# Will this change to a Trainium2 kernel pass its check?

The kernel runs 3 model parts in a row (bertb, ebf, cerebras) on the 8 cores of one Trainium2 chip. It is written with Tile and Bass and kept as a source tree under src/, which a build step joins into one file. The check builds it, runs it in the instruction-level simulator with the race detector on, and compares the outputs with a reference. The source before the change passes.

## The change

~~~diff
--- a/src/bertb/ffn.py
+++ b/src/bertb/ffn.py
@@ -15,9 +15,8 @@
     for name in ("recv", "x1T", "hidT"):
         k.nc.gpsimd.memset(k.t[name][:, :, LOC:], 0.0).then_inc(k.s.pool, 1)
     return n._replace(pool=n.pool + 4)
-def project(k, n):
+def residual(k):
     nc, s, t = k.nc, k.s, k.t
-    wo = [k.u[f"bertb_wo{h}"] for h in range(2)]
     nc.tensor.wait_ge(s.first["own"], 64)
     nc.tensor.wait_ge(s.first["rows0"], 32)
     nc.tensor.wait_ge(s.att["mx"], 2 * 16)
@@ -27,9 +26,12 @@
             part = slice(384 * b, 384 * b + 384)
             accumulate(nc, ps, [(t["ident"][0:rows, 0:m], t["own"][0:rows, i, part])], stop=False)
             accumulate(nc, ps, [(t["ones"][:, 0:m], t["rows0"][:, B_O + 384 * b : B_O + 384 * b + 384])], start=False, stop=False)
+def project(k, n):
+    nc, s, t = k.nc, k.s, k.t
+    wo = [k.u[f"bertb_wo{h}"] for h in range(2)]
     for w in wo:
         stream.arrived(nc.tensor, s, w)
-    warm(k, 1, 12)
+    warm(k, 5, 10)
     nc.tensor.wait_ge(s.rx["mix0a"], 16)
     nc.tensor.wait_ge(s.rx["mix0b"], 16)
     nc.tensor.wait_ge(s.pool, n.pool)
--- a/src/bertb/plan.py
+++ b/src/bertb/plan.py
@@ -41,7 +41,7 @@
         ("tmp1", [120, D], F32, 29952),
     ]
     return A.table(arena, A.WORK, A.END, first + over_xs + ffn)
-PE_PROJECT, PE_VEC, PE_ATTEND, PE_OUT, PE_NORM, PE_UP, PE_DOWN, PE_END = 0, 16, 19, 22, 24, 28, 52, 57
+PE_PROJECT, PE_ATTEND, PE_VEC, PE_OUT, PE_NORM, PE_UP, PE_DOWN, PE_END = 0, 16, 19, 22, 24, 28, 52, 57
 ATT = {"sc": 32, "mx": 32, "nm": 16, "rw": 16, "rc": 5, "st": 50, "ex": 50, "av": 50, "mv": 5}
 B_KQV, B_O, B_DOWN = 0, 576, 1344
 def units(ins):
--- /dev/null
+++ b/src/cerebras/fold.py
@@ -0,0 +1,47 @@
+from src.cerebras.plan import B_V
+from src.common import stream
+from src.common.mm import accumulate, cols
+from src.common.types import ALU
+from src.common.vec import column
+def bias_column(k, n):
+    b = column("cerebras_b_a")
+    k.nc.vector.tensor_copy(k.t["ba2"][:], k.t["vec"][:, b : b + 12]).then_inc(k.s.dve, 1)
+    return n._replace(dve=n.dve + 1)
+def keys_queries(k, n, bank):
+    nc, s, t = k.nc, k.s, k.t
+    nc.tensor.wait_ge(s.dve, n.dve)
+    for j, name in enumerate("qk"):
+        w = k.u[f"cerebras_{name}"]
+        stream.arrived(nc.tensor, s, w)
+        for a in range(2):
+            ps = k.arena.bank(bank, 128, 1, 2 * j + a)
+            op = accumulate(nc, ps, [(w.tensor[:, c, 128 * a : 128 * a + 128], t["ba2"][:, c : c + 1]) for c in range(12)])
+    op.then_inc(s.pe, 1)
+    nc.vector.wait_ge(s.pe, n.pe + 1)
+    bias = t["vec"][:, column("cerebras_b_q") : column("cerebras_b_k") + 2]
+    nc.vector.tensor_tensor(t["bqk2"][:], k.arena.bank(bank, 128, 4), bias, ALU.add).then_inc(s.dve, 1)
+    return n._replace(pe=n.pe + 1, dve=n.dve + 1)
+def values(k, n, bank):
+    nc, s, t = k.nc, k.s, k.t
+    w = k.u["cerebras_v"]
+    stream.arrived(nc.tensor, s, w)
+    row = k.arena.bank(bank, 1, 256)
+    accumulate(nc, row, [(t["ba2"][:, c : c + 1], w.tensor[:, c, :]) for c in range(12)]).then_inc(s.pe, 1)
+    nc.vector.wait_ge(s.first["row2"], 64)
+    nc.vector.wait_ge(s.pe, n.pe + 1)
+    b_v = t["rows2"][0:1, B_V : B_V + 256]
+    nc.vector.tensor_tensor(b_v, row, b_v, ALU.add).then_inc(s.dve, 1)
+    return n._replace(pe=n.pe + 1, dve=n.dve + 1)
+def weights(k, n, names, pe):
+    nc, s = k.nc, k.s
+    gain = cols(k.t["vec"], column("cerebras_g_a"), 12)
+    nc.vector.wait_ge(s.pe, pe)
+    for j, name in enumerate(names):
+        w, dve = k.u[f"cerebras_{name}"].tensor, n.dve + 12 * j
+        for c in range(6):
+            nc.vector.tensor_scalar(w[:, c], w[:, c], gain[c], None, ALU.mult).then_inc(s.dve, 1)
+        for c in range(6):
+            nc.vector.wait_ge(s.dve, dve + c + 1)
+            nc.vector.scalar_tensor_tensor(w[:, c], w[:, c + 6], gain[c + 6], w[:, c], ALU.mult, ALU.add).then_inc(s.dve, 1)
+    return n._replace(dve=n.dve + 12 * len(names))
+
--- a/src/cerebras/plan.py
+++ b/src/cerebras/plan.py
@@ -17,7 +17,9 @@
     return A.table(
         arena, A.WORK, A.END,
         [
-            ("hT", [128, 12, T], BF16, 0),
+            ("hx", [128, 6, T], BF16, 0),
+            ("ba2", [128, 12], BF16, 35488),
+            ("bqk2", [128, 4], F32, 35520),
             ("rows2", [128, 640], BF16, 9632),
             ("kc", [128, 2, T], BF16, 10912),
             ("qa2", [128, T], BF16, 11936),
@@ -50,7 +52,8 @@
         w = ins[f"cerebras_w_{name}"]
         a = w[:, bass.ds(pid % 2 * 256, 128)].rearrange("(k p) n -> p k n", p=128)
         b = w[:, 128:256].rearrange("(k p) n -> p k n", p=128)
-        out.append(Unit(f"cerebras_{name}", [128, 12, 256], [((heads, heads, slice(0, 128)), a), ((heads, heads, slice(128, 256)), b)], PE_PROJECT + 2 * i + 2))
+        parts = [((heads, heads, slice(0, 128)), a), ((heads, heads, slice(128, 256)), b)]
+        out.append(Unit(f"cerebras_{name}", [128, 12, 256], parts, PE_PROJECT + 2 * i + 2))
     rows = lambda name: ins[f"cerebras_w_{name}"][:, :].rearrange("(k p) n -> p k n", p=128)
     out.append(Unit("cerebras_o", [128, 12, COLS], by_chunks(rows("o"), 6), PE_NORM))
     for b in range(2):
--- a/src/cerebras/project.py
+++ b/src/cerebras/project.py
@@ -1,55 +1,42 @@
 from src.cerebras.config import SCALE, T
 from src.cerebras.plan import B_V
-from src.common import stream
 from src.common.mm import accumulate, cols, warm
 from src.common.types import ACT, ALU
-from src.common.vec import column
-def gains(k, n):
-    nc, s, t = k.nc, k.s, k.t
-    gain, bias = cols(t["vec"], column("cerebras_g_a"), 12), cols(t["vec"], column("cerebras_b_a"), 12)
-    nc.vector.wait_ge(s.rx["hand"], 16)
-    nc.scalar.wait_ge(s.rx["hand"], 16)
-    for c in range(12):
-        src = t["hand_all"][:, :, c % 6, :]
-        dst = t["hT"][:, c, :].rearrange("p (r q) -> p r q", r=8)
-        if c % 2:
-            nc.scalar.activation(out=dst, in_=src, func=ACT.Identity, bias=bias[c], scale=gain[c]).then_inc(s.act, 1)
-        else:
-            nc.vector.tensor_scalar(dst, src, gain[c], bias[c], ALU.mult, ALU.add).then_inc(s.dve, 1)
-    return n._replace(dve=n.dve + 6, act=n.act + 6)
-def transposed(k, n, name, bank):
-    nc, s, t = k.nc, k.s, k.t
-    w = k.u[f"cerebras_{name}"]
-    stream.arrived(nc.tensor, s, w)
+def transposed(k, name, bank):
+    w = k.u[f"cerebras_{name}"].tensor
     for a in range(2):
-        accumulate(nc, k.arena.bank(bank + a, 128, T), [(w.tensor[:, c, 128 * a : 128 * a + 128], t["hT"][:, c, :]) for c in range(12)]).then_inc(s.pe, 1)
+        pairs = [(w[:, c, 128 * a : 128 * a + 128], k.t["hand_all"][:, :, c, :]) for c in range(6)]
+        accumulate(k.nc, k.arena.bank(bank + a, 128, T), pairs).then_inc(k.s.pe, 1)
 def emit(k, n):
     nc, s, t = k.nc, k.s, k.t
-    warm(k, 7, 14)
+    bias = cols(t["bqk2"], 0, 4)
     nc.tensor.wait_ge(s.dve, n.dve)
     nc.tensor.wait_ge(s.act, n.act)
-    bk, bq = cols(t["vec"], column("cerebras_b_k"), 2), cols(t["vec"], column("cerebras_b_q"), 2)
-    transposed(k, n, "k", 1)
+    warm(k, 7, 10)
+    nc.tensor.wait_ge(s.rx["hand"], 16)
+    transposed(k, "k", 1)
+    nc.vector.wait_ge(s.rx["hand"], 16)
+    dst = t["hx"][:].rearrange("p c (r q) -> p c r q", r=8)
+    nc.vector.tensor_copy(dst, t["hand_all"][:].rearrange("p r c q -> p c r q")).then_inc(s.dve, 1)
     nc.vector.wait_ge(s.pe, n.pe + 1)
-    nc.vector.tensor_scalar(t["kc"][:, 0, :], k.arena.bank(1, 128, T), bk[0], None, ALU.add).then_inc(s.dve, 1)
+    nc.vector.tensor_scalar(t["kc"][:, 0, :], k.arena.bank(1, 128, T), bias[2], None, ALU.add).then_inc(s.dve, 1)
     nc.scalar.wait_ge(s.pe, n.pe + 2)
-    nc.scalar.activation(out=t["kc"][:, 1, :], in_=k.arena.bank(2, 128, T), func=ACT.Identity, bias=bk[1]).then_inc(s.act, 1)
-    transposed(k, n, "q", 3)
+    nc.scalar.activation(out=t["kc"][:, 1, :], in_=k.arena.bank(2, 128, T), func=ACT.Identity, bias=bias[3]).then_inc(s.act, 1)
+    transposed(k, "q", 3)
     nc.vector.wait_ge(s.pe, n.pe + 4)
-    nc.vector.tensor_scalar(t["qa2"][:], k.arena.bank(3, 128, T), bq[0], SCALE, ALU.add, ALU.mult).then_inc(s.dve, 1)
-    nc.vector.tensor_scalar(t["qb_raw"][:], k.arena.bank(4, 128, T), bq[1], SCALE, ALU.add, ALU.mult).then_inc(s.dve, 1)
-    nc.vector.wait_ge(s.dve, n.dve + 3)
+    nc.vector.tensor_scalar(t["qa2"][:], k.arena.bank(3, 128, T), bias[0], SCALE, ALU.add, ALU.mult).then_inc(s.dve, 1)
+    nc.vector.tensor_scalar(t["qb_raw"][:], k.arena.bank(4, 128, T), bias[1], SCALE, ALU.add, ALU.mult).then_inc(s.dve, 1)
+    nc.vector.wait_ge(s.dve, n.dve + 4)
     nc.vector.tensor_scalar(t["qb2"][:], t["qb_raw"][:, 0:128], t["par"][:, 1:2], None, ALU.mult).then_inc(s.dve, 1)
-    nc.vector.wait_ge(s.dve, n.dve + 4)
+    nc.vector.wait_ge(s.dve, n.dve + 5)
     nc.vector.scalar_tensor_tensor(t["qb2"][:], t["qb_raw"][:, 128:256], t["par"][:, 0:1], t["qb2"][:], ALU.mult, ALU.add).then_inc(s.dve, 1)
+    nc.tensor.wait_ge(s.dve, n.dve + 1)
     w = k.u["cerebras_v"]
-    stream.arrived(nc.tensor, s, w)
-    nc.tensor.wait_ge(s.first["row2"], 64)
     for i in range(2):
         ps = k.arena.bank(5 + i, 128, T)
         accumulate(nc, ps, [(t["ones"][:, 0:128], t["rows2"][:, B_V : B_V + 256])], stop=False)
-        accumulate(nc, ps, [(t["hT"][:, c, 128 * i : 128 * i + 128], w.tensor[:, c, :]) for c in range(12)], start=False).then_inc(s.pe, 1)
+        accumulate(nc, ps, [(t["hx"][:, c, 128 * i : 128 * i + 128], w.tensor[:, c, :]) for c in range(6)], start=False).then_inc(s.pe, 1)
         nc.scalar.wait_ge(s.pe, n.pe + 5 + i)
         nc.scalar.copy(t["vc"][:, i, :], ps).then_inc(s.act, 1)
-    return n._replace(pe=n.pe + 6, dve=n.dve + 5, act=n.act + 3)
+    return n._replace(pe=n.pe + 6, dve=n.dve + 6, act=n.act + 3)
 
--- a/src/ebf/hand.py
+++ b/src/ebf/hand.py
@@ -1,7 +1,7 @@
 from src.common import exchange, norm
-from src.common.mm import halves, warm
+from src.common.mm import halves
 from src.ebf.config import EPS
-def emit(k, n):
+def norm_rows(k, n):
     nc, s, t = k.nc, k.s, k.t
     m, x = 32, t["y1"][0:32, :]
     nc.gpsimd.wait_ge(s.tx, 96)
@@ -12,14 +12,18 @@
     nc.vector.wait_ge(s.act, n.act)
     norm.stats(nc, s, n.dve, n.pool, halves(x), t["stat"], m, 0, EPS, t["par"], shift=False)
     norm.apply(nc, s, n.dve + 3, n.pool + 2, t["xhat3"][:], x, t["stat"], m, 0)
-    warm(k, 1, 8)
-    nc.tensor.wait_ge(s.dve, n.dve + 4)
+    return n._replace(dve=n.dve + 4, pool=n.pool + 2)
+def send(k, n, dve):
+    nc, s, t = k.nc, k.s, k.t
+    m = 32
+    nc.tensor.wait_ge(s.dve, dve)
     for c in range(6):
         op = nc.tensor.transpose(k.arena.bank16(0, 128, m, m * c), t["xhat3"][:, 128 * c : 128 * c + 128], t["ident"][0:m, 0:m])
     op.then_inc(s.pe, 1)
     nc.vector.wait_ge(s.pe, n.pe + 1)
     nc.vector.tensor_copy(t["hand_own"][:].rearrange("p c q -> p (c q)"), k.arena.bank16(0, 128, 6 * m)).then_inc(s.dve, 1)
-    nc.gpsimd.wait_ge(s.dve, n.dve + 5)
-    exchange.gather(k, t["hand_all"][:].rearrange("p r c q -> p r (c q)"), t["hand_own"][:].rearrange("p c q -> p (c q)"), "hand", "R p f -> S p R f")
-    return n._replace(dve=n.dve + 5, pool=n.pool + 2, pe=n.pe + 1)
+    nc.gpsimd.wait_ge(s.dve, n.dve + 1)
+    to, mine = t["hand_all"][:].rearrange("p r c q -> p r (c q)"), t["hand_own"][:].rearrange("p c q -> p (c q)")
+    exchange.gather(k, to, mine, "hand", "R p f -> S p R f")
+    return n._replace(dve=n.dve + 1, pe=n.pe + 1)
 
--- a/src/ebf/mlp.py
+++ b/src/ebf/mlp.py
@@ -1,5 +1,5 @@
 from src.common import norm, stream, transpose
-from src.common.mm import accumulate, cols, halves, pair, warm
+from src.common.mm import accumulate, cols, halves, pair
 from src.common.types import ACT
 from src.common.vec import column
 from src.ebf.config import D, EPS, OWN
@@ -12,8 +12,10 @@
     norm.apply(nc, s, n.dve + 3, n.pool + 2, halves(t["xhat2"][:]), x, t["stat"], OWN, 0)
     nc.scalar.wait_ge(s.dve, n.dve + 4)
     nc.scalar.copy(halves(t["x2"][:]), x).then_inc(s.act, 1)
-    warm(k, 2, 8)
-    nc.tensor.wait_ge(s.dve, n.dve + 4)
+    return n._replace(dve=n.dve + 4, pool=n.pool + 2, act=n.act + 1)
+def turn(k, n, dve):
+    nc, s, t = k.nc, k.s, k.t
+    nc.tensor.wait_ge(s.dve, dve)
     transpose.to_psum(nc, s, k.arena, t["xhat2"], t["ident"], OWN, (0, 1))
     outs = [t["h2T"][:, c, :] for c in range(6)]
     gain, bias = cols(t["vec"], column("ebf_g_m"), 6), cols(t["vec"], column("ebf_b_m"), 6)
@@ -21,11 +23,11 @@
     transpose.out_dve(nc, s, k.arena, outs, gain, bias, OWN, 0)
     nc.scalar.wait_ge(s.pe, n.pe + 2)
     transpose.out_act(nc, s, k.arena, outs, gain, bias, OWN, 1)
-    return n._replace(dve=n.dve + 7, pool=n.pool + 2, act=n.act + 4, pe=n.pe + 2)
-def up(k, n):
+    return n._replace(dve=n.dve + 3, act=n.act + 3, pe=n.pe + 2)
+def up(k, n, dve):
     nc, s, t = k.nc, k.s, k.t
     bias = cols(t["vec"], column("ebf_b_mup"), 12)
-    nc.tensor.wait_ge(s.dve, n.dve)
+    nc.tensor.wait_ge(s.dve, dve)
     nc.tensor.wait_ge(s.act, n.act)
     for h in range(12):
         w = k.u[f"ebf_up{h // 6}"]
--- a/src/ebf/plan.py
+++ b/src/ebf/plan.py
@@ -14,10 +14,10 @@
 PE_PROJECT = PE_ATTEND + 7
 PE_MERGE = PE_PROJECT + 8
 PE_NORM_M = PE_MERGE + 4
-PE_UP = PE_NORM_M + 2
+PE_UP = PE_NORM_M + 3
 PE_DOWN = PE_UP + 12
 PE_HAND = PE_DOWN + 1
-PE_END = PE_HAND + 1
+PE_END = PE_HAND + 2
 B_V, B_MERGE, B_DOWN = 0, 768, 1536
 PB = 1552
 def tensors(arena):
--- a/src/schedule.py
+++ b/src/schedule.py
@@ -2,6 +2,7 @@
 from src.bertb import attend, ffn, load, norms, output, project
 from src.bertb import plan as bertb_plan
 from src.cerebras import attend as cer_attend
+from src.cerebras import fold
 from src.cerebras import load as cer_load
 from src.cerebras import mlp as cer_mlp
 from src.cerebras import out as cer_out
@@ -53,18 +54,19 @@
     n = project.frames(k, n)
     n = project.emit(k, n)
     n = project.half_of_b(k, n)
-    n = vec.transpose(nc, s, n, k.arena, t["vec_rows"], t["ident"], t["vec"], 0)
-    n = taps.gate(k, n)
     n = attend.emit(k, n)
     n = attend.send_a(k, n)
     attend.send_b(k)
     n = ffn.pads(k, n)
     load.late_sync(k)
     ebf_load.rows(k, n.pool)
-    n = taps.merge(k, n)
+    ffn.residual(k)
+    n = vec.transpose(nc, s, n, k.arena, t["vec_rows"], t["ident"], t["vec"], 4)
     n = ffn.project(k, n)
     stream.load(nc, s, [u for u in k.u.values() if bertb_plan.PE_OUT < u.after <= ebf_plan.PE_ATTEND])
     n = norms.norm_a(k, n)
+    n = taps.gate(k, n)
+    n = taps.merge(k, n)
     before_up = n
     ffn.up(k, n)
     n = ffn.down(k, before_up)
@@ -87,18 +89,26 @@
     stream.load(k.nc, k.s, [u for u in k.u.values() if u.after > ebf_plan.PE_ATTEND])
     n = merge.project(k, n)
     n = merge.emit(k, n)
+    n = fold.bias_column(k, n)
     n = mlp.norm_m(k, n)
+    normed = n.dve
+    n = fold.keys_queries(k, n, 3)
+    n = mlp.turn(k, n, normed)
     before_up = n
-    mlp.up(k, n)
-    n = mlp.down(k, before_up)
-    n = hand.emit(k, n)
+    mlp.up(k, n, n.dve)
+    n = fold.weights(k, n, "kq", ebf_plan.PE_NORM_M + 1)
+    n = mlp.down(k, before_up._replace(dve=n.dve))
+    n = hand.norm_rows(k, n)
+    normed = n.dve
+    n = fold.values(k, n, 1)
+    n = hand.send(k, n, normed)
+    n = fold.weights(k, n, "v", ebf_plan.PE_HAND + 1)
     ebf_output.send(k, n)
     exchange.collect(k, "out0", output.SENDS)
     return n
 def cerebras(k, n, pid):
     n = cer_load.masks(k, n)
     cer_load.residual(k, pid)
-    n = cer_project.gains(k, n)
     n = cer_project.emit(k, n)
     n = cer_attend.emit(k, n)
     n = cer_out.emit(k, n)
~~~

## Review

The diff moves vec.transpose, taps.gate and taps.merge later inside the bertb part of src/schedule.py, and threads new fold steps through ebf. From that hunk: what order of steps surrounds those moves, and which counts does each step receive?

~~~text
$ cat -n src/schedule.py | sed -n '28,107p'
28	        pid = nc.sync.partition_id()
29	        units = stream.place(arena, bertb_plan.units(ins) + ebf_plan.units(ins, dram["pbpad"], pid) + cer_plan.units(ins, pid))
30	        k = Kernel(nc, sems.alloc(tc), t, units, arena, ins, dram)
31	        done = {(k.s.done, 1): [dram["y0"][:]], (k.s.done, 2): [dram["y1"][:]], (k.s.done, 3): [t["y2_all0"][:]]}
32	        rest = [x[:] for name, x in t.items() if name != "y2_all0"] + [u.tensor[:] for u in units.values()]
33	        done[k.s.done, 4] = rest + [arena.psum[:]] + [dram[x][:] for x in ("y1_all", "xpad", "pbpad")]
34	        with tc.tile_critical(name="stack", done=done):
35	            n = bertb(k, pid)
36	            n = ebf(k, n, pid)
37	            cerebras(k, n, pid)
38	        store(tc, outs, dram, t)
39	def bertb(k, pid):
40	    nc, s, t = k.nc, k.s, k.t
41	    n = Counts()
42	    consts.load_id(nc, s, t)
43	    load.first_act(k)
44	    load.first_sync(k)
45	    n = consts.emit(nc, s, n, t)
46	    load.first_pool(k)
47	    load.rows_sync(k)
48	    load.own_sync(k, pid)
49	    vec.load(nc, s, k.ins, t["vec_rows"])
50	    cer_load.columns(k, pid)
51	    ebf_load.position_bias(k)
52	    stream.load(nc, s, [u for u in k.u.values() if u.after <= bertb_plan.PE_OUT])
53	    n = project.frames(k, n)
54	    n = project.emit(k, n)
55	    n = project.half_of_b(k, n)
56	    n = vec.transpose(nc, s, n, k.arena, t["vec_rows"], t["ident"], t["vec"], 0)
57	    n = taps.gate(k, n)
58	    n = attend.emit(k, n)
59	    n = attend.send_a(k, n)
60	    attend.send_b(k)
61	    n = ffn.pads(k, n)
62	    load.late_sync(k)
63	    ebf_load.rows(k, n.pool)
64	    n = taps.merge(k, n)
65	    n = ffn.project(k, n)
66	    stream.load(nc, s, [u for u in k.u.values() if bertb_plan.PE_OUT < u.after <= ebf_plan.PE_ATTEND])
67	    n = norms.norm_a(k, n)
68	    before_up = n
69	    ffn.up(k, n)
70	    n = ffn.down(k, before_up)
71	    n = norms.norm_m1(k, n, bertb_plan.PE_END - 1)
72	    return taps.select(k, n)
73	def ebf(k, n, pid):
74	    n = norm_in.emit(k, n)
75	    n = ebf_project.keys(k, n)
76	    n = ebf_project.values(k, n)
77	    ebf_project.send(k, n)
78	    n = norms.norm_m0(k, n, bertb_plan.PE_END)
79	    output.send(k, n)
80	    n = gate.up(k, n)
81	    n = ebf_project.queries(k, n)
82	    n = gate.scale(k, n)
83	    n = taps.late_pads(k, n)
84	    n = ebf_attend.emit(k, n)
85	    n = cer_load.zero(k, n)
86	    cer_load.rows(k, n, pid)
87	    stream.load(k.nc, k.s, [u for u in k.u.values() if u.after > ebf_plan.PE_ATTEND])
88	    n = merge.project(k, n)
89	    n = merge.emit(k, n)
90	    n = mlp.norm_m(k, n)
91	    before_up = n
92	    mlp.up(k, n)
93	    n = mlp.down(k, before_up)
94	    n = hand.emit(k, n)
95	    ebf_output.send(k, n)
96	    exchange.collect(k, "out0", output.SENDS)
97	    return n
98	def cerebras(k, n, pid):
99	    n = cer_load.masks(k, n)
100	    cer_load.residual(k, pid)
101	    n = cer_project.gains(k, n)
102	    n = cer_project.emit(k, n)
103	    n = cer_attend.emit(k, n)
104	    n = cer_out.emit(k, n)
105	    n = cer_mlp.norm_m(k, n)
106	    exchange.collect(k, "out1", ebf_output.SENDS)
107	    n = cer_mlp.up(k, n)
~~~

vec.transpose moves from line 56, before attend.emit, to after ffn.residual, with bank argument 0 becoming 4, and taps.gate and taps.merge move after norms.norm_a at line 67. Which bank, counts and waits does vec.transpose itself use in src/common/vec.py?

~~~text
$ cat -n src/common/vec.py | sed -n '1,60p'
1	from concourse import bass
2	COLUMNS = [
3	    ("bertb_b_up", 24), ("ebf_g_a", 6), ("ebf_b_a", 6), ("ebf_g_g", 6), ("ebf_b_g", 6), ("ebf_b_q", 6), ("ebf_b_k", 6),
4	    ("ebf_b_in", 24), ("ebf_b_o", 6), ("ebf_b_out", 6), ("bertb_g_a", 6), ("bertb_b_a", 6), ("ebf_g_m", 6), ("ebf_b_m", 6), (None, 8),
5	    ("ebf_g_s", 12), ("ebf_b_s", 12), ("ebf_taps", 84), ("ebf_b_mup", 12), (None, 8),
6	    ("ebf_merge_taps", 36), ("cerebras_g_a", 12), ("cerebras_b_a", 12), ("cerebras_g_m", 12), ("cerebras_b_m", 12),
7	    ("cerebras_b_q", 2), ("cerebras_b_k", 2), ("cerebras_b_up", 6), (None, 34),
8	]
9	BY_CORE = ("cerebras_b_q", "cerebras_b_k")
10	N_DMA = sum(name is not None for name, _ in COLUMNS) - len(BY_CORE)
11	def column(name):
12	    c = 0
13	    for other, n in COLUMNS:
14	        if other == name:
15	            return c
16	        c += n
17	    raise KeyError(name)
18	def load(nc, s, ins, rows):
19	    nc.sync.wait_ge(s.dve, 2)
20	    for name, n in COLUMNS:
21	        if name and name not in BY_CORE:
22	            c = column(name)
23	            nc.sync.dma_start(out=rows[c % 128 : c % 128 + n, c // 128, :], in_=bass.AP(ins[name], 0, [[128, n], [1, 128]])).then_inc(
24	                s.first["vec"], 16
25	            )
26	def transpose(nc, s, n, arena, rows, ident, vec, bank):
27	    nc.tensor.wait_ge(s.first["vec"], 16 * N_DMA)
28	    nc.tensor.wait_ge(s.first["vec2"], 64)
29	    for i in range(3):
30	        nc.tensor.transpose(arena.bank16(bank, 128, 128, 128 * i), rows[:, i, :], ident[:]).then_inc(s.pe, 1)
31	    nc.vector.wait_ge(s.pe, n.pe + 3)
32	    nc.vector.tensor_copy(vec[:], arena.bank16(bank, 128, 384)).then_inc(s.dve, 1)
33	    return n._replace(pe=n.pe + 3, dve=n.dve + 1)
~~~

The lines show three PE transposes into the given bank, one DVE copy to vec, and no wait on earlier readers of the bank. So bank 4 (16-bit, 384 wide) and the banks opened by ffn.residual matter. From the ffn hunk: which banks do residual and project use, and on which waits?

~~~text
$ cat -n src/bertb/ffn.py | sed -n '1,75p'
1	from src.bertb.config import LOC, WIDE
2	from src.bertb.plan import B_DOWN, B_O
3	from src.common import stream
4	from src.common.mm import accumulate, pair, warm
5	from src.common.types import ACT
6	from src.common.vec import column
7	COLS = (slice(0, 64), slice(64, WIDE))
8	ORDER = (1, 0)
9	def halves(k, i, bank):
10	    if i:
11	        return [pair(k.arena, bank, 128)[:, b] for b in range(2)]
12	    return [k.arena.bank(bank, 64, 384, row0=64 * b) for b in range(2)]
13	def pads(k, n):
14	    k.nc.gpsimd.memset(k.t["rows1"][:], 0.0).then_inc(k.s.pool, 1)
15	    for name in ("recv", "x1T", "hidT"):
16	        k.nc.gpsimd.memset(k.t[name][:, :, LOC:], 0.0).then_inc(k.s.pool, 1)
17	    return n._replace(pool=n.pool + 4)
18	def project(k, n):
19	    nc, s, t = k.nc, k.s, k.t
20	    wo = [k.u[f"bertb_wo{h}"] for h in range(2)]
21	    nc.tensor.wait_ge(s.first["own"], 64)
22	    nc.tensor.wait_ge(s.first["rows0"], 32)
23	    nc.tensor.wait_ge(s.att["mx"], 2 * 16)
24	    for i in ORDER:
25	        rows, m = ((64, 64), (120, 128))[i]
26	        for b, ps in enumerate(halves(k, i, 2 * i)):
27	            part = slice(384 * b, 384 * b + 384)
28	            accumulate(nc, ps, [(t["ident"][0:rows, 0:m], t["own"][0:rows, i, part])], stop=False)
29	            accumulate(nc, ps, [(t["ones"][:, 0:m], t["rows0"][:, B_O + 384 * b : B_O + 384 * b + 384])], start=False, stop=False)
30	    for w in wo:
31	        stream.arrived(nc.tensor, s, w)
32	    warm(k, 1, 12)
33	    nc.tensor.wait_ge(s.rx["mix0a"], 16)
34	    nc.tensor.wait_ge(s.rx["mix0b"], 16)
35	    nc.tensor.wait_ge(s.pool, n.pool)
36	    for i in ORDER:
37	        for r in range(8):
38	            for b, ps in enumerate(halves(k, i, 2 * i)):
39	                w = wo[r % 2].tensor[:, r // 2, 384 * b : 384 * b + 384]
40	                op = accumulate(nc, ps, [(t["recv"][:, r, COLS[i]], w)], start=False, stop=r == 7)
41	        op.then_inc(s.pe, 1)
42	    return n._replace(pe=n.pe + 2)
43	def up(k, n):
44	    nc, s, t = k.nc, k.s, k.t
45	    nc.tensor.wait_ge(s.dve, n.dve)
46	    nc.tensor.wait_ge(s.act, n.act)
47	    for h in range(24):
48	        w = k.u[f"bertb_up{h // 6}"]
49	        if h % 6 == 0:
50	            stream.arrived(nc.tensor, s, w)
51	        ps, free = k.arena.bank(h % 4, 128, LOC), (s.act, n.act + h - 3) if h >= 4 else None
52	        weights = lambda c: w.tensor[:, c, 128 * (h % 6) : 128 * (h % 6) + 128]
53	        accumulate(nc, ps, [(weights(c), t["x1T"][:, c, 0:LOC]) for c in range(6)], after=free).then_inc(s.pe, 1)
54	        nc.scalar.wait_ge(s.pe, n.pe + h + 1)
55	        bias = t["vec"][:, column("bertb_b_up") + h : column("bertb_b_up") + h + 1]
56	        nc.scalar.activation(out=t["hidT"][:, h, 0:LOC], in_=ps, func=ACT.Gelu_apprx_tanh, bias=bias).then_inc(s.act, 1)
57	    return n._replace(pe=n.pe + 24, act=n.act + 24)
58	def down(k, n):
59	    nc, s, t = k.nc, k.s, k.t
60	    for i in ORDER:
61	        m = (64, 128)[i]
62	        for b, ps in enumerate(halves(k, i, 4 + 2 * i)):
63	            bias = t["rows0"][:, B_DOWN + 384 * b : B_DOWN + 384 * b + 384]
64	            accumulate(nc, ps, [(t["ones"][:, 0:m], bias)], stop=False)
65	            for c in range(3):
66	                accumulate(nc, ps[:, 128 * c : 128 * c + 128], [(t["x1T"][:, 3 * b + c, COLS[i]], t["ident"][:])], start=False, stop=False)
67	    for h in range(24):
68	        w = k.u[f"bertb_down{h // 6}"]
69	        if h % 6 == 0:
70	            stream.arrived(nc.tensor, s, w)
71	        nc.tensor.wait_ge(s.act, n.act + h + 1)
72	        for i in ORDER:
73	            for b, ps in enumerate(halves(k, i, 4 + 2 * i)):
74	                op = accumulate(nc, ps, [(t["hidT"][:, h, COLS[i]], w.tensor[:, h % 6, 384 * b : 384 * b + 384])], start=False, stop=h == 23)
75	            if h == 23 or (h % 6 == 5 and i == ORDER[1]):
~~~

By ffn.py and the diff, residual and project use banks 2 i upward, with warm(k, 5, 10) between their products, while vec uses bank 4; which attend banks precede them is open. norms.norm_a is now the first step after vec that may read the vec tile. Which columns, engines and waits does src/bertb/norms.py give those reads?

~~~text
$ cat -n src/bertb/norms.py | sed -n '1,70p'
1	from src.bertb.config import EPS
2	from src.common import norm, transpose
3	from src.common.mm import cols, halves, pair, warm
4	from src.common.types import ALU
5	from src.common.vec import column
6	def stats0(k, n, ps, shift):
7	    nc, s, stat = k.nc, k.s, k.t["stat"]
8	    nc.vector.bn_stats(out=stat[:, 0:6], in_=ps).then_inc(s.dve, 1)
9	    nc.vector.wait_ge(s.dve, n.dve + 1)
10	    nc.vector.tensor_copy(stat[0:64, 6:12], stat[64:128, 0:6]).then_inc(s.dve, 1)
11	    nc.vector.wait_ge(s.dve, n.dve + 2)
12	    two = stat[0:64, 0:12].rearrange("p (a b) -> p a b", a=2)
13	    nc.vector.bn_aggr(out=stat[0:64, norm.MEAN : norm.VAR + 1], in_=two).then_inc(s.dve, 1)
14	    norm.rstd(nc, s, n.dve + 3, n.pool, stat, 64, 0, EPS, k.t["par"])
15	    if shift:
16	        norm.shift_op(nc, s, n.pool + 2, stat, 64, 0)
17	    nc.vector.wait_ge(s.pool, n.pool + 2 + shift)
18	    last = norm.SHIFT if shift else norm.RSTD
19	    nc.vector.tensor_copy(stat[64:128, norm.MEAN : last + 1], stat[0:64, norm.MEAN : last + 1]).then_inc(s.dve, 1)
20	def norm_a(k, n):
21	    nc, s, t = k.nc, k.s, k.t
22	    gain, bias = cols(t["vec"], column("bertb_g_a"), 6), cols(t["vec"], column("bertb_b_a"), 6)
23	    x1, x0 = pair(k.arena, 2, 120), k.arena.bank(0, 128, 384)
24	    nc.vector.wait_ge(s.pe, n.pe - 1)
25	    norm.stats(nc, s, n.dve, n.pool, x1, t["stat"], 120, 16, EPS, t["par"], shift=False)
26	    norm.apply(nc, s, n.dve + 3, n.pool + 2, halves(t["zhat1"][:]), x1, t["stat"], 120, 16)
27	    nc.vector.wait_ge(s.pe, n.pe)
28	    stats0(k, n._replace(dve=n.dve + 4, pool=n.pool + 2), x0, True)
29	    nc.scalar.wait_ge(s.dve, n.dve + 8)
30	    norm.normalize(nc, s, t["zhat0"][:], x0, t["stat"], 128, 0)
31	    warm(k, 1, 5)
32	    nc.tensor.wait_ge(s.dve, n.dve + 4)
33	    transpose.to_psum(nc, s, k.arena, t["zhat1"], t["ident"], 120, (4, 5))
34	    outs = [t["x1T"][:, c, 64:184] for c in range(6)]
35	    nc.vector.wait_ge(s.pe, n.pe + 1)
36	    transpose.out_dve(nc, s, k.arena, outs, gain, bias, 120, 4)
37	    nc.scalar.wait_ge(s.pe, n.pe + 2)
38	    transpose.out_act(nc, s, k.arena, outs, gain, bias, 120, 5)
39	    warm(k, 1, 7)
40	    nc.tensor.wait_ge(s.act, n.act + 1)
41	    for c in range(3):
42	        op = nc.tensor.transpose(k.arena.bank16(6 + c // 2, 128, 128, 128 * (c % 2)), t["zhat0"][:, 128 * c : 128 * c + 128], t["ident"][:])
43	        if c:
44	            op.then_inc(s.pe, 1)
45	    for b in range(2):
46	        nc.vector.wait_ge(s.pe, n.pe + 3 + b)
47	        for c in ((0, 1), (2,))[b]:
48	            for half in range(2):
49	                src = k.arena.bank16(6 + b, 128, 64, 128 * (c % 2) + 64 * half)
50	                chunk = c + 3 * half
51	                nc.vector.tensor_scalar(t["x1T"][:, chunk, 0:64], src, gain[chunk], bias[chunk], ALU.mult, ALU.add).then_inc(s.dve, 1)
52	    return n._replace(dve=n.dve + 17, pool=n.pool + 5, act=n.act + 4, pe=n.pe + 4)
53	def norm_m1(k, n, pe):
54	    nc, s, t = k.nc, k.s, k.t
55	    ps = pair(k.arena, 6, 120)
56	    nc.vector.wait_ge(s.first["bcast"], 32)
57	    nc.vector.wait_ge(s.pe, pe)
58	    norm.stats(nc, s, n.dve, n.pool, ps, t["stat"], 120, 16, EPS, t["par"], shift=False)
59	    nc.vector.wait_ge(s.dve, n.dve + 3)
60	    scale(k, n._replace(dve=n.dve + 3, pool=n.pool + 2), halves(t["tmp1"][:]), ps, halves(t["gm_bm"][:, 0, :]), t["stat"][0:120, 16:32])
61	    nc.vector.scalar_tensor_tensor(
62	        t["y0b"][:], t["tmp1"][:], t["stat"][0:120, 16 + norm.RSTD : 17 + norm.RSTD], t["gm_bm"][:, 1, :], ALU.mult, ALU.add
63	    ).then_inc(s.dve, 1)
64	    return n._replace(dve=n.dve + 5, pool=n.pool + 2)
65	def norm_m0(k, n, pe):
66	    nc, s, t = k.nc, k.s, k.t
67	    ps = k.arena.bank(4, 128, 384)
68	    nc.vector.wait_ge(s.first["bcast0"], 64)
69	    nc.vector.wait_ge(s.pe, pe)
70	    stats0(k, n, ps, False)
~~~

norms.py shows norm_a reading vec on DVE and ACT after s.dve waits above n.dve, and rewriting bank 4 behind PE's wait for n.dve + 4. The vec_rows tile, however, is now read after attend and ffn.pads. From the bertb plan hunk: do vec_rows and vec lie in its table, and which units carry PE_VEC or PE_ATTEND?

~~~text
$ cat -n src/bertb/plan.py | sed -n '1,76p'
1	from concourse import bass
2	from src.bertb.config import D, HALF, LOC, T, WIDE
3	from src.common import arena as A
4	from src.common.stream import Unit, by_chunks
5	from src.common.types import BF16, F32
6	PAD = T + 8
7	def tensors(arena):
8	    first = [
9	        ("xs", [128, 10, D], BF16, 0),
10	        ("xT", [128, 6, PAD], BF16, 15360),
11	        ("wkqv", [128, 3, 6, 192], BF16, 30816),
12	        ("ka", [128, T], BF16, 42336),
13	        ("kb", [128, T], BF16, 44896),
14	        ("qa", [128, T], BF16, 47456),
15	        ("qbn", [64, PAD], BF16, 50016),
16	        ("qb", [128, 8 * HALF], BF16, 52608),
17	        ("vab", [128, 10, 2, 128], BF16, 54080),
18	        ("recv", [128, 8, WIDE], BF16, 59200),
19	        ("rows0", [128, 2112], BF16, 62272),
20	        ("own", [120, 2, D], BF16, 67136),
21	        ("gm_bm", [120, 2, D], BF16, 70208),
22	        ("pm", [128, 8], F32, 73280),
23	        ("nm", [128, 16], BF16, 73312),
24	        ("y0a", [128, 384], BF16, 73568),
25	        ("y0b", [120, D], BF16, 75104),
26	    ]
27	    over_xs = [
28	        ("pt", [128, 4, 512], BF16, 0),
29	        ("mixa", [64, PAD], BF16, 4096),
30	        ("send", [128, 8, LOC], BF16, 6688),
31	        ("rinv", [64, 512], F32, 9632),
32	        ("kept", [64, 2, 480], F32, 11680),
33	    ]
34	    ffn = [
35	        ("zhat0", [128, 384], BF16, 15392),
36	        ("zhat1", [120, D], BF16, 16896),
37	        ("x1T", [128, 6, WIDE], BF16, 18432),
38	        ("hidT", [128, 24, WIDE], BF16, 20736),
39	        ("tmp0", [128, 384], F32, 15392),
40	        ("gm_bm0", [128, 2, 384], BF16, 33024),
41	        ("tmp1", [120, D], F32, 29952),
42	    ]
43	    return A.table(arena, A.WORK, A.END, first + over_xs + ffn)
44	PE_PROJECT, PE_VEC, PE_ATTEND, PE_OUT, PE_NORM, PE_UP, PE_DOWN, PE_END = 0, 16, 19, 22, 24, 28, 52, 57
45	ATT = {"sc": 32, "mx": 32, "nm": 16, "rw": 16, "rc": 5, "st": 50, "ex": 50, "av": 50, "mv": 5}
46	B_KQV, B_O, B_DOWN = 0, 576, 1344
47	def units(ins):
48	    wo, up, down = ins["bertb_w_o"], ins["bertb_w_up"], ins["bertb_w_down"]
49	    lo, hi = slice(0, 64), slice(64, 128)
50	    out = []
51	    for h in range(2):
52	        a = bass.AP(wo, 128 * h * D, [[D, 64], [192 * D, 4], [1, D]])
53	        b = bass.AP(wo, 64 * D, [[D, 64], [192 * D, 4], [1, D]])
54	        out.append(Unit(f"bertb_wo{h}", [128, 4, D], [(lo, a), (hi, b)], PE_NORM))
55	    for b in range(4):
56	        src = up[:, 768 * b : 768 * b + 768].rearrange("(k p) n -> p k n", p=128)
57	        out.append(Unit(f"bertb_up{b}", [128, 6, 768], by_chunks(src, 3), PE_UP + 6 * b + 6))
58	    for b in range(4):
59	        src = down[768 * b : 768 * b + 768, :].rearrange("(k p) n -> p k n", p=128)
60	        out.append(Unit(f"bertb_down{b}", [128, 6, D], by_chunks(src, 3), PE_DOWN + b + 1 + b // 3))
61	    return out
~~~

The bertb table holds no vec_rows or vec tile, and units use only thresholds from PE_NORM on. Hazards to settle are vec_rows and vec placement, attend's use of banks 4 and 5, taps buffers and order, ba2 and bqk2 bytes, bank 3 readers, and stream slot order. From the diff's names: where are vec_rows, PE_VEC and PE_ATTEND used, and which vec readers exist?

~~~text
$ grep -rnE 'vec_rows|PE_VEC|PE_ATTEND|t\["vec"\]|WORK|def warm|35[3-6][0-9][0-9]\)' src
src/ebf/norm_in.py:18:        gain, bias = cols(t["vec"], column(g), 6), cols(t["vec"], column(b), 6)
src/ebf/mlp.py:19:    gain, bias = cols(t["vec"], column("ebf_g_m"), 6), cols(t["vec"], column("ebf_b_m"), 6)
src/ebf/mlp.py:27:    bias = cols(t["vec"], column("ebf_b_mup"), 12)
src/ebf/project.py:13:    bias = cols(t["vec"], column("ebf_b_k"), 6)
src/ebf/project.py:62:    bias = cols(t["vec"], column("ebf_b_q"), 6)
src/ebf/merge.py:10:    bias = cols(t["vec"], column("ebf_b_o"), 6)
src/ebf/gate.py:10:    bias = cols(t["vec"], column("ebf_b_in"), 24)
src/ebf/gate.py:62:    gain, bias = cols(t["vec"], column("ebf_g_s"), 12), cols(t["vec"], column("ebf_b_s"), 12)
src/ebf/plan.py:13:PE_ATTEND = PE_SCALE + 1
src/ebf/plan.py:14:PE_PROJECT = PE_ATTEND + 7
src/ebf/plan.py:24:    diagonals = A.table(arena, A.DIAG, A.WORK, [("dg7", [128, 12, 7, 128], BF16, 0), ("dg3", [128, 12, 3, 128], BF16, 21504)])
src/ebf/plan.py:26:        arena, A.WORK, A.END,
src/ebf/plan.py:44:            ("key_all", [128, 8, 6, OWN], BF16, 35648),
src/ebf/plan.py:78:        out.append(Unit(f"ebf_bias{b}", [LOC, 6, D], parts[0:2], PE_ATTEND + 2 + 4 * b, parts[2]))
src/ebf/conv.py:20:    bias = cols(t["vec"], column("ebf_b_out"), 6)
src/ebf/taps.py:7:    b_q = k.t["vec"][:, column("ebf_b_q") : column("ebf_b_q") + 6]
src/ebf/taps.py:12:    mid = k.t["vec"][:, column("ebf_merge_taps") + 12 : column("ebf_merge_taps") + 24]
src/ebf/taps.py:35:        tap = t["vec"][:, first + c : first + c + 12 * (taps - 1) + 1 : 12]
src/schedule.py:49:    vec.load(nc, s, k.ins, t["vec_rows"])
src/schedule.py:56:    n = vec.transpose(nc, s, n, k.arena, t["vec_rows"], t["ident"], t["vec"], 0)
src/schedule.py:66:    stream.load(nc, s, [u for u in k.u.values() if bertb_plan.PE_OUT < u.after <= ebf_plan.PE_ATTEND])
src/schedule.py:87:    stream.load(k.nc, k.s, [u for u in k.u.values() if u.after > ebf_plan.PE_ATTEND])
src/common/mm.py:7:def warm(k, bank, n):
src/common/arena.py:9:WORK = DIAG + DIAG_BYTES
src/common/consts.py:12:            ("vec_rows", [128, 3, 128], BF16, 3072),
src/common/consts.py:24:    nc.vector.memset(t["vec_rows"][:], 0.0).then_inc(s.dve, 1)
src/common/vec.py:24:                s.first["vec"], 16
src/common/vec.py:27:    nc.tensor.wait_ge(s.first["vec"], 16 * N_DMA)
src/cerebras/mlp.py:12:    gain, bias = cols(t["vec"], column("cerebras_g_m"), 12), cols(t["vec"], column("cerebras_b_m"), 12)
src/cerebras/mlp.py:40:    bias = cols(t["vec"], column("cerebras_b_up"), 6)
src/cerebras/project.py:9:    gain, bias = cols(t["vec"], column("cerebras_g_a"), 12), cols(t["vec"], column("cerebras_b_a"), 12)
src/cerebras/project.py:31:    bk, bq = cols(t["vec"], column("cerebras_b_k"), 2), cols(t["vec"], column("cerebras_b_q"), 2)
src/cerebras/plan.py:8:PE_ATTEND = PE_PROJECT + 6
src/cerebras/plan.py:9:PE_OUT = PE_ATTEND + 9
src/cerebras/plan.py:18:        arena, A.WORK, A.END,
src/cerebras/plan.py:38:            ("y2_all1", [128, D], BF16, 35488),
src/cerebras/load.py:10:            row = k.t["vec_rows"][c % 128 + i : c % 128 + i + 1, c // 128, :]
src/bertb/plan.py:43:    return A.table(arena, A.WORK, A.END, first + over_xs + ffn)
src/bertb/plan.py:44:PE_PROJECT, PE_VEC, PE_ATTEND, PE_OUT, PE_NORM, PE_UP, PE_DOWN, PE_END = 0, 16, 19, 22, 24, 28, 52, 57
src/bertb/ffn.py:55:        bias = t["vec"][:, column("bertb_b_up") + h : column("bertb_b_up") + h + 1]
(41 lines in all)
~~~

The grep shows vec_rows in the consts table, and the bertb PE_VEC and PE_ATTEND constants on their definition line alone. ba2 (35488 to 35512) and bqk2 (35520 to 35536) sit below key_all at 35648 but at the start of y2_all1. From that plan line: which ebf tiles span 35488 to 35536 while fold runs?

~~~text
$ cat -n src/ebf/plan.py | sed -n '6,84p'
6	from src.ebf.config import D, LOC, MID, OWN
7	PE_NORM = before.PE_END
8	PE_KEYS = PE_NORM + 2
9	PE_VALUES = PE_KEYS + 6
10	PE_GATE = PE_VALUES + 2
11	PE_QUERIES = PE_GATE + 26
12	PE_SCALE = PE_QUERIES + 6
13	PE_ATTEND = PE_SCALE + 1
14	PE_PROJECT = PE_ATTEND + 7
15	PE_MERGE = PE_PROJECT + 8
16	PE_NORM_M = PE_MERGE + 4
17	PE_UP = PE_NORM_M + 2
18	PE_DOWN = PE_UP + 12
19	PE_HAND = PE_DOWN + 1
20	PE_END = PE_HAND + 1
21	B_V, B_MERGE, B_DOWN = 0, 768, 1536
22	PB = 1552
23	def tensors(arena):
24	    diagonals = A.table(arena, A.DIAG, A.WORK, [("dg7", [128, 12, 7, 128], BF16, 0), ("dg3", [128, 12, 3, 128], BF16, 21504)])
25	    return diagonals | A.table(
26	        arena, A.WORK, A.END,
27	        [
28	            ("rows1", [128, 2304], BF16, 0),
29	            ("mixn", [128, D], BF16, 4608),
30	            ("mixT1", [128, 6, LOC], BF16, 6144),
31	            ("aT", [128, 12, LOC], BF16, 9632),
32	            ("uT", [128, 12, LOC], BF16, 12512),
33	            ("cT", [128, 12, LOC], BF16, 15392),
34	            ("sq", [128, 12, LOC], BF16, 18272),
35	            ("mean_g", [128, LOC], F32, 21152),
36	            ("var_g", [LOC, 2], F32, 21632),
37	            ("diag_g", [LOC, LOC], F32, 27840),
38	            ("gated", [128, 12, MID], BF16, 22112),
39	            ("pairT", [128, 12, MID], BF16, 24576),
40	            ("mT", [128, 12, 128], BF16, 15392),
41	            ("ones_f", [128, 128], F32, 27328),
42	            ("prob", [128, 2, D], BF16, 29344),
43	            ("probT", [128, 2, 6, 128], BF16, 32416),
44	            ("key_all", [128, 8, 6, OWN], BF16, 35648),
45	            ("value_all", [128, 6, D], BF16, 44864),
46	            ("xhat", [LOC, D], BF16, 54080),
47	            ("haT", [128, 6, LOC], BF16, 55616),
48	            ("hgT", [128, 6, LOC], BF16, 57056),
49	            ("key_own", [128, 6, OWN], BF16, 58496),
50	            ("value_own", [OWN, D], BF16, 59648),
51	            ("qT", [128, 6, 128], BF16, 61184),
52	            ("x2", [OWN, D], BF16, 65792),
53	            ("xhat2", [OWN, D], BF16, 67328),
54	            ("h2T", [128, 6, OWN], BF16, 68864),
55	            ("hid1T", [128, 12, 128], BF16, 18464),
56	            ("y1", [OWN, D], BF16, 61184),
57	            ("hand_all", [128, 8, 6, 32], BF16, 62720),
58	            ("max_sum", [LOC, 24], F32, 28320),
59	            ("sel", [LOC, 128], BF16, 27040),
60	            ("ha_own", [128, 6, 128], BF16, 68672),
61	            ("xhat3", [32, D], BF16, 54080),
62	            ("hand_own", [128, 6, 32], BF16, 58496),
63	        ],
64	    )
65	def units(ins, pbpad, pid):
66	    w = lambda name, c0, c1: ins[f"ebf_w_{name}"][:, c0:c1].rearrange("(k p) n -> p k n", p=128)
67	    rows = lambda name, r0, r1: ins[f"ebf_w_{name}"][r0:r1, :].rearrange("(k p) n -> p k n", p=128)
68	    out = [
69	        Unit("ebf_k", [128, 6, D], by_chunks(w("k", 0, D), 3), PE_VALUES),
70	        Unit("ebf_v", [128, 6, D], by_chunks(w("v", 0, D), 3), PE_GATE),
71	    ]
72	    for b, done in ((2, 6), (3, 12), (0, 19), (1, 26)):
73	        out.append(Unit(f"ebf_in{b}", [128, 6, D], by_chunks(w("in", D * b, D * b + D), 3), PE_GATE + done))
74	    out.append(Unit("ebf_q", [128, 6, D], by_chunks(w("q", 0, D), 3), PE_SCALE))
75	    for b in range(2):
76	        window = lambda q: bass.AP(pbpad, pid * -32 + (736 - 256 * (2 - q) + 6 * b * PB), [[1, 40], [PB, 6], [1, D]])
77	        parts = [(slice(40 * q, 40 * q + 40), window(q)) for q in range(3)]
78	        out.append(Unit(f"ebf_bias{b}", [LOC, 6, D], parts[0:2], PE_ATTEND + 2 + 4 * b, parts[2]))
79	    for b in range(2):
80	        out.append(Unit(f"ebf_out{b}", [128, 6, D], by_chunks(rows("out", D * b, D * b + D), 3), PE_PROJECT))
81	    out.append(Unit("ebf_o", [128, 6, D], by_chunks(w("o", 0, D), 3), PE_MERGE))
82	    for b in range(2):
83	        out.append(Unit(f"ebf_merge{b}", [128, 6, D], by_chunks(rows("merge", D * b, D * b + D), 3), PE_NORM_M))
84	    for b in range(2):
~~~

In the ebf table probT ends at 32416 + 2*6*128*2 = 35488 and key_all starts at 35648, so ba2 and bqk2 meet no ebf tile. y2_all1 and other cerebras tiles remain. From the plan hunk: which cerebras tiles cover 0 to 3072 and 35488 to 35536, and what order and thresholds do the cerebras units get?

~~~text
$ cat -n src/cerebras/plan.py | sed -n '1,66p'
1	from concourse import bass
2	from src.common import arena as A
3	from src.common.stream import Unit, by_chunks
4	from src.common.types import BF16, F32
5	from src.cerebras.config import COLS, D, HID, T
6	from src.ebf import plan as before
7	PE_PROJECT = before.PE_END
8	PE_ATTEND = PE_PROJECT + 6
9	PE_OUT = PE_ATTEND + 9
10	PE_NORM = PE_OUT + 2
11	PE_UP = PE_NORM + 4
12	PE_DOWN = PE_UP + 6
13	PE_SUM = PE_DOWN + 8
14	PE_END = PE_SUM + 2
15	B_V, B_O, B_DOWN = 0, 256, 448
16	def tensors(arena):
17	    return A.table(
18	        arena, A.WORK, A.END,
19	        [
20	            ("hT", [128, 12, T], BF16, 0),
21	            ("rows2", [128, 640], BF16, 9632),
22	            ("kc", [128, 2, T], BF16, 10912),
23	            ("qa2", [128, T], BF16, 11936),
24	            ("qb_raw", [128, T], BF16, 12448),
25	            ("qb2", [128, 128], BF16, 12960),
26	            ("vc", [128, 2, T], BF16, 13216),
27	            ("mask", [128, 3, T], BF16, 28448),
28	            ("prob2", [128, 3, T], BF16, 14240),
29	            ("prob2T", [128, 3, 2, 128], BF16, 15776),
30	            ("mix_own", [128, 384], BF16, 17312),
31	            ("xs2", [128, 2, COLS], BF16, 18080),
32	            ("row_own", [128, 2, COLS + 12], BF16, 18848),
33	            ("soft", [128, 8], F32, 19680),
34	            ("mix_all", [128, 8, 384], BF16, 19712),
35	            ("row_all", [128, 8, 2, COLS + 12], BF16, 25856),
36	            ("xhat4", [128, 2, D], BF16, 32416),
37	            ("y2_all0", [128, D], BF16, 32416),
38	            ("y2_all1", [128, D], BF16, 35488),
39	            ("h4T", [128, 12, T], BF16, 38560),
40	            ("hid4T", [128, 6, T], BF16, 44704),
41	            ("part", [128, 2, D], BF16, 47776),
42	            ("sum_all", [128, 8, 2, COLS], BF16, 53920),
43	            ("y2", [128, 2, COLS], BF16, 60064),
44	        ],
45	    )
46	def units(ins, pid):
47	    heads = slice(None)
48	    out = []
49	    for i, name in enumerate("kqv"):
50	        w = ins[f"cerebras_w_{name}"]
51	        a = w[:, bass.ds(pid % 2 * 256, 128)].rearrange("(k p) n -> p k n", p=128)
52	        b = w[:, 128:256].rearrange("(k p) n -> p k n", p=128)
53	        out.append(Unit(f"cerebras_{name}", [128, 12, 256], [((heads, heads, slice(0, 128)), a), ((heads, heads, slice(128, 256)), b)], PE_PROJECT + 2 * i + 2))
54	    rows = lambda name: ins[f"cerebras_w_{name}"][:, :].rearrange("(k p) n -> p k n", p=128)
55	    out.append(Unit("cerebras_o", [128, 12, COLS], by_chunks(rows("o"), 6), PE_NORM))
56	    for b in range(2):
57	        out.append(Unit(f"cerebras_up{b}", [128, 6, HID], by_chunks(rows("up")[:, 6 * b : 6 * b + 6], 3), PE_DOWN))
58	    for b in range(2):
59	        out.append(Unit(f"cerebras_down{b}", [128, 6, 768], by_chunks(rows("down")[:, :, 768 * b : 768 * b + 768], 3), PE_SUM))
60	    return out
~~~

hx (0 to 3072) stays inside old hT; 35488 to 35536 lies in xhat4 and y2_all1, and k, q, v are last used in emit at PE_PROJECT + 2, 4, 6. fold now needs q and k on PE before mlp.up. From stream.arrived in fold: how does src/common/stream.py choose slots, and what does each load wait for?

~~~text
$ cat -n src/common/stream.py | sed -n '1,75p'
1	from typing import NamedTuple
2	from src.common.arena import BASE, N_SLOT, SLOT
3	from src.common.sems import N_LOAD
4	from src.common.types import BF16
5	class Unit(NamedTuple):
6	    name: str
7	    shape: list
8	    halves: list
9	    done: int
10	    third: tuple = ()
11	def by_chunks(source, k):
12	    rows = slice(None)
13	    return [((rows, slice(0, k)), source[:, 0:k]), ((rows, slice(k, None)), source[:, k:])]
14	class Placed(NamedTuple):
15	    name: str
16	    tensor: object
17	    number: int
18	    halves: list
19	    after: int
20	    third: tuple
21	def place(arena, units):
22	    out = {}
23	    for u, unit in enumerate(units):
24	        assert len(unit.halves) == 2, unit.name
25	        t = arena.place(unit.name, unit.shape, BF16, BASE + u % N_SLOT * SLOT)
26	        out[unit.name] = Placed(unit.name, t, u, unit.halves, units[u - N_SLOT].done if u >= N_SLOT else 0, unit.third)
27	    return out
28	def load(nc, s, units):
29	    for p in units:
30	        if p.after:
31	            nc.sync.wait_ge(s.pe, p.after)
32	        if p.number >= N_LOAD:
33	            nc.sync.wait_ge(s.load[p.number % N_LOAD], 32 * (p.number // N_LOAD))
34	        for index, source in p.halves:
35	            nc.sync.dma_start(out=p.tensor[index], in_=source).then_inc(s.load[p.number % N_LOAD], 16)
36	        if p.third:
37	            nc.sync.dma_start(out=p.tensor[p.third[0]], in_=p.third[1]).then_inc(s.first[p.name], 16)
38	def arrived(engine, s, p):
39	    engine.wait_ge(s.load[p.number % N_LOAD], 32 * (p.number // N_LOAD + 1))
40	    if p.third:
41	        engine.wait_ge(s.first[p.name], 16)
~~~

stream.py gives unit u the slot of unit u - N_SLOT and makes sync wait for that unit's done count. Bank 3 in fold and banks 4 and 5 in ffn also need earlier users. From those names: what is N_SLOT, and which lines place pairs or rotating banks in mlp and merge?

~~~text
$ grep -rnE 'N_SLOT.* = |N_LOAD.* = |^N_SLOT|= pair\(|[ (]pair\(k|att\["(av|mv|st|rc|mx)"\]|bank\([^,]*[%+]|bank(16)?\([45],' src
src/ebf/mlp.py:9:    x = pair(k.arena, 4, OWN)
src/ebf/mlp.py:34:        ps, free = k.arena.bank(h % 4, 128, OWN), (s.act, n.act + h - 3) if h >= 4 else None
src/ebf/mlp.py:43:        ps = pair(k.arena, 6, 128)[:, b]
src/ebf/mlp.py:53:            op = accumulate(nc, pair(k.arena, 6, 128)[:, b], [(t["hid1T"][:, h, :], w.tensor[:, h % 6, 384 * b : 384 * b + 384])], start=False, stop=h == 11)
src/ebf/mlp.py:57:    nc.vector.tensor_copy(t["y1"][:, 0:384], pair(k.arena, 6, OWN)[:, 0]).then_inc(s.dve, 1)
src/ebf/mlp.py:59:    nc.scalar.copy(t["y1"][:, 384:], pair(k.arena, 6, OWN)[:, 1]).then_inc(s.act, 1)
src/ebf/project.py:16:        ps = k.arena.bank(2 + m % 2, 128, LOC)
src/ebf/project.py:35:        ps = pair(k.arena, 6, 128)[:, b]
src/ebf/project.py:40:    nc.vector.tensor_copy(t["value_own"][:, 0:384], pair(k.arena, 6, OWN)[:, 0]).then_inc(s.dve, 1)
src/ebf/project.py:42:    nc.scalar.copy(t["value_own"][:, 384:], pair(k.arena, 6, OWN)[:, 1]).then_inc(s.act, 1)
src/ebf/project.py:64:        ps, free = k.arena.bank(6 + m % 2, 128, LOC), (s.act, n.act + m - 1) if m >= 2 else None
src/ebf/merge.py:26:        ps = k.arena.bank(2 + m % 4, 128, MID)
src/ebf/merge.py:46:        ps = pair(k.arena, 4, 128)[:, b]
src/ebf/merge.py:70:            op = accumulate(nc, pair(k.arena, 4, 128)[:, b], [(t["mT"][:, c, :], w[:, 384 * b : 384 * b + 384])], start=False, stop=c == 11)
src/ebf/gate.py:23:        ps, free = k.arena.bank(i % 4, 128, LOC), (s.act, n.act + i - 3) if i >= 4 else None
src/ebf/gate.py:34:    accumulate(k.nc, k.arena.bank(4, 128, LOC), [(ones, k.t["uT"][:, c, :]) for c in range(12)]).then_inc(k.s.pe, 1)
src/ebf/gate.py:40:    nc.vector.tensor_scalar(t["mean_g"][:], k.arena.bank(4, 128, LOC), 1.0 / CH, None, ALU.mult).then_inc(s.dve, 1)
src/ebf/gate.py:48:    var = k.arena.bank(5, LOC, 1)
src/ebf/gate.py:59:    accumulate(nc, k.arena.bank(4, 128, LOC), [(t["ones_f"][0:LOC, :], t["diag_g"][:])]).then_inc(s.pe, 1)
src/ebf/gate.py:61:    nc.vector.tensor_tensor(t["cT"][:], t["cT"][:], everywhere(k.arena.bank(4, 128, LOC)), ALU.mult).then_inc(s.dve, 1)
src/ebf/attend.py:15:    ps = k.arena.bank(2 * (h % 2), 128, 768)
src/ebf/attend.py:33:        nc.scalar.wait_ge(att["st"], ATT["st"] + h - 1)
src/ebf/attend.py:35:        out=t["prob"][0:LOC, h % 2, :], in_=k.arena.bank(2 * (h % 2), LOC, 768), func=ACT.Exp, bias=t["max_sum"][:, h : h + 1],
src/ebf/attend.py:46:    op.then_inc(att["st"], 1)
src/ebf/attend.py:50:    engine.wait_ge(att["st"], ATT["st"] + h + 1)
src/ebf/attend.py:52:        engine.wait_ge(att["av"], ATT["av"] + h - 1)
src/ebf/attend.py:55:        k.nc.scalar.copy(dst, src).then_inc(att["rc"], 1)
src/ebf/attend.py:57:        k.nc.vector.tensor_copy(dst, src).then_inc(att["mx"], 1)
src/ebf/attend.py:65:    accumulate(nc, ps, [(t["probT"][:, h % 2, g, :], t["value_all"][:, g, HEAD * h : HEAD * h + HEAD]) for g in range(6)]).then_inc(att["av"], 1)
src/ebf/attend.py:100:    nc.vector.wait_ge(att["av"], ATT["av"] + HEADS)
src/common/arena.py:4:N_SLOT = 11
src/common/sems.py:2:N_LOAD = 8
src/cerebras/mlp.py:46:        ps, free = k.arena.bank(1 + h % 4, 128, T), (s.act, n.act + h - 3) if h >= 4 else None
src/cerebras/mlp.py:60:            w, ps = k.u[f"cerebras_down{j // 2}"].tensor, k.arena.bank(4 * i + j, 128, 384)
src/cerebras/project.py:25:        accumulate(nc, k.arena.bank(bank + a, 128, T), [(w.tensor[:, c, 128 * a : 128 * a + 128], t["hT"][:, c, :]) for c in range(12)]).then_inc(s.pe, 1)
src/cerebras/project.py:40:    nc.vector.tensor_scalar(t["qb_raw"][:], k.arena.bank(4, 128, T), bq[1], SCALE, ALU.add, ALU.mult).then_inc(s.dve, 1)
src/cerebras/project.py:49:        ps = k.arena.bank(5 + i, 128, T)
src/cerebras/out.py:9:    bank = lambda i: k.arena.bank(3 + i, 128, COLS)
src/bertb/project.py:63:        ps = k.arena.bank(4 + g % 4, 128, size)
src/bertb/project.py:88:        ps = k.arena.bank(4 + c % 2, 128, 128, 128 * i)
(64 lines in all)
~~~

N_SLOT is 11, so k, q and v wait on units eleven earlier, likely bias and out ones done before PE_NORM_M. norm_m reads pair 4, clear of bank 3; merge.py:26, with bank 2 + m % 4, takes bank 3 too, and its drain is not shown. For the moved taps steps: which engine runs gate and merge, what do they write, and which waits and counts do they use?

~~~text
$ cat -n src/ebf/taps.py | sed -n '1,70p'
1	from src.common.types import ALU
2	from src.common.vec import column
3	from src.ebf.config import LOC, OWN, own
4	def gate(k, n):
5	    k.nc.gpsimd.wait_ge(k.s.dve, n.dve)
6	    k.nc.gpsimd.wait_ge(k.s.pool, n.pool)
7	    b_q = k.t["vec"][:, column("ebf_b_q") : column("ebf_b_q") + 6]
8	    k.nc.gpsimd.tensor_scalar(b_q, b_q, 0.125, None, ALU.mult).then_inc(k.s.pool, 1)
9	    diagonals(k, "dg7", column("ebf_taps"), 7)
10	    return n._replace(pool=n.pool + 13)
11	def merge(k, n):
12	    mid = k.t["vec"][:, column("ebf_merge_taps") + 12 : column("ebf_merge_taps") + 24]
13	    k.nc.gpsimd.tensor_scalar(mid, mid, 1.0, None, ALU.add).then_inc(k.s.pool, 1)
14	    k.nc.gpsimd.wait_ge(k.s.pool, n.pool + 1)
15	    diagonals(k, "dg3", column("ebf_merge_taps"), 3)
16	    return n._replace(pool=n.pool + 13)
17	def select(k, n):
18	    k.nc.gpsimd.memset(k.t["ones_f"][:], 1.0).then_inc(k.s.pool, 1)
19	    for name, first in (("sel", OWN), ("ha_own", OWN), ("qT", LOC)):
20	        k.nc.gpsimd.memset(k.t[name][..., first:], 0.0).then_inc(k.s.pool, 1)
21	    k.nc.gpsimd.wait_ge(k.s.pool, n.pool + 4)
22	    k.nc.gpsimd.tensor_copy(k.t["sel"][:, 0:OWN].rearrange("p (g q) -> p g q", g=3), own(k.t["ident"][0:LOC, 0:LOC])).then_inc(k.s.pool, 1)
23	    return n._replace(pool=n.pool + 5)
24	def late_pads(k, n):
25	    k.nc.gpsimd.wait_ge(k.s.pool, n.pool)
26	    k.nc.gpsimd.memset(k.t["prob"][96:128], 0.0).then_inc(k.s.pool, 1)
27	    k.nc.gpsimd.wait_ge(k.s.dve, n.dve)
28	    k.nc.gpsimd.wait_ge(k.s.pool, n.pool + 1)
29	    for name in ("mT", "hid1T"):
30	        k.nc.gpsimd.memset(k.t[name][:, :, OWN:], 0.0).then_inc(k.s.pool, 1)
31	    return n._replace(pool=n.pool + 3)
32	def diagonals(k, out, first, taps):
33	    t, shape = k.t, [128, taps, 128]
34	    for c in range(12):
35	        tap = t["vec"][:, first + c : first + c + 12 * (taps - 1) + 1 : 12]
36	        eye = t["ident"][:].unsqueeze(1).broadcast_to(shape)
37	        k.nc.gpsimd.tensor_tensor(t[out][:, c], eye, tap.unsqueeze(2).broadcast_to(shape), ALU.mult).then_inc(k.s.pool, 1)
~~~

taps.gate and taps.merge run on gpsimd and add 13 pool counts each; gate waits for n.dve and n.pool, merge for n.pool + 1; norm_m1 then makes DVE wait for later pool counts. Still open is bank 4 for vec and bank 5 for warm right after attend. From the moved call: which banks does bertb attend read last, and does att mx at 32 in residual cover them?

~~~text
$ cat -n src/bertb/attend.py | sed -n '8,87p'
8	N_KEY = T // 128
9	N_UNIT = sum(-(-q // 128) for _, _, q in CHUNKS)
10	RING = 4
11	def units(c):
12	    _, q0, nq = CHUNKS[c]
13	    return [(q0 + u, min(128, nq - u)) for u in range(0, nq, 128)]
14	def unit0(c):
15	    return sum(len(units(i)) for i in range(c))
16	def mix_bank(c):
17	    return 7 - c % 2
18	def score(k, c, u, half):
19	    nc, att = k.nc, k.s.att
20	    head, (q, m) = CHUNKS[c][0], units(c)[u]
21	    j = 2 * (unit0(c) + u) + half
22	    banks = k.arena.bank(2 * (j % 2), m, 1024).rearrange("p (b x) -> p b x", b=2)
23	    for b in range(2):
24	        key = 640 * half + 320 * b
25	        after = (att["mx"], j - 1) if j >= 2 and b == 0 else None
26	        op = accumulate(nc, banks[:, b, 0:320], [(k.t[f"q{head}"][:, q : q + m], k.t[f"k{head}"][:, key : key + 320])], after=after)
27	    op.then_inc(att["sc"], 1)
28	    nc.vector.wait_ge(att["sc"], j + 1)
29	    nc.vector.tensor_reduce(k.t["pm"][0:m, j % 8 : j % 8 + 1], banks[:, :, 0:320], AX.XY, ALU.max).then_inc(att["mx"], 1)
30	def negate(k, c, u):
31	    nc, att = k.nc, k.s.att
32	    m, g = units(c)[u][1], unit0(c) + u
33	    nc.vector.wait_ge(att["mx"], 2 * g + 2)
34	    if g >= 8:
35	        nc.vector.wait_ge(att["rw"], g - 7)
36	    nc.vector.tensor_reduce(k.t["nm"][0:m, g % 8 : g % 8 + 1], k.t["pm"][0:m, 2 * g % 8 : 2 * g % 8 + 2], AX.X, ALU.max, negate=True).then_inc(att["nm"], 1)
37	def turn(k, c, u):
38	    nc, att = k.nc, k.s.att
39	    m, g = units(c)[u][1], unit0(c) + u
40	    nc.tensor.wait_ge(att["nm"], g + 1)
41	    if u == 0 and c >= 2:
42	        nc.tensor.wait_ge(att["mv"], c - 1)
43	    row = k.arena.bank(mix_bank(c), 1, m, 128 * u, row0=64)
44	    nc.tensor.matmul(row, k.t["nm"][0:m, g % 8 : g % 8 + 1], k.t["ident"][0:m, 0:m], start=True, stop=True).then_inc(att["rw"], 1)
45	def row_copy(k, c):
46	    head, q0, nq = CHUNKS[c]
47	    k.nc.scalar.wait_ge(k.s.att["rw"], unit0(c + 1))
48	    k.nc.scalar.copy(k.t[f"q{head}"][64:65, q0 : q0 + nq], k.arena.bank(mix_bank(c), 1, nq, row0=64)).then_inc(k.s.att["rc"], 1)
49	def turned(k, c, i):
50	    nc, att = k.nc, k.s.att
51	    head, q0, nq = CHUNKS[c]
52	    e = N_KEY * c + i
53	    if i == 0:
54	        nc.tensor.wait_ge(att["rc"], c + 1)
55	    keys, queries = k.t[f"k{head}"][:, 128 * i : 128 * i + 128], k.t[f"q{head}"][:, q0 : q0 + nq]
56	    accumulate(nc, k.arena.bank(4 + e % 2, 128, nq), [(keys, queries)], after=(att["ex"], e - 1) if e >= 2 else None).then_inc(att["st"], 1)
57	def exponential(k, c, i):
58	    nc, att = k.nc, k.s.att
59	    nq, e = CHUNKS[c][2], N_KEY * c + i
60	    nc.scalar.wait_ge(att["st"], e + 1)
61	    if e >= RING:
62	        nc.scalar.wait_ge(att["av"], e - RING + 1)
63	    nc.scalar.activation(out=k.t["pt"][:, e % RING, 0:nq], in_=k.arena.bank(4 + e % 2, 128, nq), func=ACT.Exp).then_inc(att["ex"], 1)
64	def product(k, c, i):
65	    nc, att = k.nc, k.s.att
66	    head, _, nq = CHUNKS[c]
67	    e = N_KEY * c + i
68	    values, exps = k.t["vab"][:, i, "ab".index(head), :], k.t["pt"][:, e % RING, 0:nq]
69	    accumulate(
70	        nc, k.arena.bank(mix_bank(c), 128, nq), [(values, exps)], start=i == 0, stop=i == N_KEY - 1, after=(att["ex"], e + 1)
71	    ).then_inc(att["av"], 1)
72	def inverse(k, n, c):
73	    nc, s, att, t = k.nc, k.s, k.s.att, k.t
74	    nq = CHUNKS[c][2]
75	    nc.scalar.wait_ge(att["av"], N_KEY * (c + 1))
76	    if c:
77	        nc.scalar.wait_ge(att["mv"], c)
78	    nc.scalar.activation(out=t["rinv"][:, 0:nq], in_=k.arena.bank(mix_bank(c), 64, nq, row0=64), func=ACT.Ln).then_inc(s.act, 1)
79	    nc.scalar.wait_ge(s.act, n.act + 2 * c + 1)
80	    nc.scalar.activation(out=t["rinv"][:, 0:nq], in_=t["rinv"][:, 0:nq], func=ACT.Exp, scale=-1.0).then_inc(s.act, 1)
81	def mix(k, n, c):
82	    nc, s, att, t = k.nc, k.s, k.s.att, k.t
83	    head, q0, nq = CHUNKS[c]
84	    num, rinv = k.arena.bank(mix_bank(c), 64, nq), t["rinv"][:, 0:nq]
85	    nc.vector.wait_ge(s.act, n.act + 2 * c + 2)
86	    if head == "a":
87	        nc.vector.tensor_tensor(t["mixa"][:, q0 : q0 + nq], num, rinv, ALU.mult).then_inc(att["mv"], 1)
~~~

attend.py answered for bank 4 and 5: ACT reads bank 4 + e % 2 and each product makes PE wait for att ex e + 1 before the next step. The drain of bank 3 in merge.py and the three-dimensional hand_all operand of matmul were not read. Does the changed kernel pass the build, the race detector and the comparison?

## Verdict

1. The change delays vec.transpose and both taps steps in bertb, and folds the gain into the k, q, v weights and the bias into bqk2 and the B_V part of rows2.
2. Banks 4 and 5: PE transposes vec_rows into bank 4 after attend, and DVE copies it into vec. attend.py 56-71 has ACT read them and each product wait att ex e + 1, so PE has waited already. residual has PE wait for mx 32 before it writes banks 0, 2 and 3. norm_a rewrites bank 4 behind n.dve + 4 (norms.py 32), above the vec copy.
3. vec readers: norm_a on DVE and ACT follows those same waits. taps.gate waits n.dve and n.pool; norm_m1 follows later pool counts, likely carrying dg7 and dg3 to ebf.
4. Bytes: probT ends at 35488, key_all starts at 35648; ba2 and bqk2 fit between. xhat4 and y2_all1 overlap them, likely later. hx lies inside old hT.
5. Slots: N_SLOT is 11, so k, q, v follow units likely done before fold, and no cycle appears.
6. Counts: keys_queries adds one PE count, values one; PE_UP + 1 and PE_END + 2 match. emit waits n.dve, which includes weights v.
7. Values: twelve chunks were two affine copies of six, so summed scaled weights plus the W b bias are equal up to bf16 rounding.
8. Heaviest, open: for bank 3 in fold, keys_queries has PE wait for s.dve and the loads of q and k, not for ACT; norm_m reads pair 4, and the drain of merge.py:26 was not read. The matmul over hand_all's strided view is open too. Both likely hold.

Forecast: passes.

## The check

~~~text
tile_stack_bertb_ebf_cerebras.py: 43 modules, 2032 lines
Relative error of output 0 in the simulator: 3.541e-03
Relative error of output 1 in the simulator: 5.658e-03
Relative error of output 2 in the simulator: 6.468e-03
1 passed
~~~

## What the pass rests on

The run passed with relative errors of 3.541e-03, 5.658e-03 and 6.468e-03, so bank 3 and the strided hand_all operand, left open above, did hold. The candidate is PE's wait for n.dve + 1 in src/cerebras/project.py, from the diff. In the changed file, does any other PE wait in emit stand between the DVE copy into hx and the v products?

~~~text
$ cat -n src/cerebras/project.py | sed -n '1,42p'
1	from src.cerebras.config import SCALE, T
2	from src.cerebras.plan import B_V
3	from src.common.mm import accumulate, cols, warm
4	from src.common.types import ACT, ALU
5	def transposed(k, name, bank):
6	    w = k.u[f"cerebras_{name}"].tensor
7	    for a in range(2):
8	        pairs = [(w[:, c, 128 * a : 128 * a + 128], k.t["hand_all"][:, :, c, :]) for c in range(6)]
9	        accumulate(k.nc, k.arena.bank(bank + a, 128, T), pairs).then_inc(k.s.pe, 1)
10	def emit(k, n):
11	    nc, s, t = k.nc, k.s, k.t
12	    bias = cols(t["bqk2"], 0, 4)
13	    nc.tensor.wait_ge(s.dve, n.dve)
14	    nc.tensor.wait_ge(s.act, n.act)
15	    warm(k, 7, 10)
16	    nc.tensor.wait_ge(s.rx["hand"], 16)
17	    transposed(k, "k", 1)
18	    nc.vector.wait_ge(s.rx["hand"], 16)
19	    dst = t["hx"][:].rearrange("p c (r q) -> p c r q", r=8)
20	    nc.vector.tensor_copy(dst, t["hand_all"][:].rearrange("p r c q -> p c r q")).then_inc(s.dve, 1)
21	    nc.vector.wait_ge(s.pe, n.pe + 1)
22	    nc.vector.tensor_scalar(t["kc"][:, 0, :], k.arena.bank(1, 128, T), bias[2], None, ALU.add).then_inc(s.dve, 1)
23	    nc.scalar.wait_ge(s.pe, n.pe + 2)
24	    nc.scalar.activation(out=t["kc"][:, 1, :], in_=k.arena.bank(2, 128, T), func=ACT.Identity, bias=bias[3]).then_inc(s.act, 1)
25	    transposed(k, "q", 3)
26	    nc.vector.wait_ge(s.pe, n.pe + 4)
27	    nc.vector.tensor_scalar(t["qa2"][:], k.arena.bank(3, 128, T), bias[0], SCALE, ALU.add, ALU.mult).then_inc(s.dve, 1)
28	    nc.vector.tensor_scalar(t["qb_raw"][:], k.arena.bank(4, 128, T), bias[1], SCALE, ALU.add, ALU.mult).then_inc(s.dve, 1)
29	    nc.vector.wait_ge(s.dve, n.dve + 4)
30	    nc.vector.tensor_scalar(t["qb2"][:], t["qb_raw"][:, 0:128], t["par"][:, 1:2], None, ALU.mult).then_inc(s.dve, 1)
31	    nc.vector.wait_ge(s.dve, n.dve + 5)
32	    nc.vector.scalar_tensor_tensor(t["qb2"][:], t["qb_raw"][:, 128:256], t["par"][:, 0:1], t["qb2"][:], ALU.mult, ALU.add).then_inc(s.dve, 1)
33	    nc.tensor.wait_ge(s.dve, n.dve + 1)
34	    w = k.u["cerebras_v"]
35	    for i in range(2):
36	        ps = k.arena.bank(5 + i, 128, T)
37	        accumulate(nc, ps, [(t["ones"][:, 0:128], t["rows2"][:, B_V : B_V + 256])], stop=False)
38	        accumulate(nc, ps, [(t["hx"][:, c, 128 * i : 128 * i + 128], w.tensor[:, c, :]) for c in range(6)], start=False).then_inc(s.pe, 1)
39	        nc.scalar.wait_ge(s.pe, n.pe + 5 + i)
40	        nc.scalar.copy(t["vc"][:, i, :], ps).then_inc(s.act, 1)
41	    return n._replace(pe=n.pe + 6, dve=n.dve + 6, act=n.act + 3)
~~~

The lines answer no: between the hx copy at line 20 and the v products at line 38, line 33 is PE's one wait in emit on a DVE count above n.dve; the q products at line 25 add none. Does the check fail once line 33 is gone, and by which report?

Line 33 of src/cerebras/project.py makes PE wait for s.dve n.dve + 1, the count of the DVE copy from hand_all into hx at line 20. Apart from line 33, PE waits for hand at line 16, then reads hand_all, and waits for no DVE count above n.dve before it reads hx at line 38. Without line 33 the copy and the v products have no order between engines. The race detector should name the DVE write and the PE read of hx, even if the copy likely ends first while PE runs the k and q products.

~~~diff
--- a/src/cerebras/project.py
+++ b/src/cerebras/project.py
@@ -30,7 +30,6 @@
     nc.vector.tensor_scalar(t["qb2"][:], t["qb_raw"][:, 0:128], t["par"][:, 1:2], None, ALU.mult).then_inc(s.dve, 1)
     nc.vector.wait_ge(s.dve, n.dve + 5)
     nc.vector.scalar_tensor_tensor(t["qb2"][:], t["qb_raw"][:, 128:256], t["par"][:, 0:1], t["qb2"][:], ALU.mult, ALU.add).then_inc(s.dve, 1)
-    nc.tensor.wait_ge(s.dve, n.dve + 1)
     w = k.u["cerebras_v"]
     for i in range(2):
         ps = k.arena.bank(5 + i, 128, T)
~~~

The build should succeed, then the run should stop with a RaceCondition between the DVE tensor_copy into hx at line 20 and a PE matmul reading hx, now at line 37 of src/cerebras/project.py.

~~~text
tile_stack_bertb_ebf_cerebras.py: 43 modules, 2031 lines
E   concourse.bass_interp.WorkerRaceCondition: Worker process crashed during simulation: 1 (exit code 1), 2 (exit code 1), 4 (exit code 1), 5 (exit code 1), 6 (exit code 1), 7 (exit code 1)
E   Worker 1 raised bass_rust.RaceCondition: Single-core race (core 0)
E   READ(timed_kernel/hx_170) without proper synchronization with prior op WRITE(timed_kernel/hx_170) which is DVE instruction #245, but this READ is only synchronized with DVE instructions through #244.
E   Prior Instruction I-4750 : DVE TensorCopy wait:S[rx_hand]>=16 out=[dt.bfloat16@timed_kernel/hx_170_set:[[1536, 128], [1, 1536]]] in=[dt.bfloat16@timed_kernel/hand_all_164_set:[[1536, 128], [32, 6], [192, 8], [1, 32]]]  update:S[dve]++1 layer=timed_kernel
E   Current Instruction I-4775 :  PE Matmult out=[dt.float32@psum_set+2560:[[4096, 128], [1, 256]]] in=[dt.bfloat16@timed_kernel/cerebras_v_228_set:[[3072, 128], [1, 256]], dt.bfloat16@timed_kernel/hx_170_set:[[1536, 128], [1, 128]]] start_tensor_calc=False stop_tensor_calc=False tile_size=(128, 128) tile_position=(0, 0)  layer=timed_kernel
E   Prior WRITE AP: PhysicalAccessPattern(ap=[[1536, 128], [1, 1536]], offset=0, dtype=dt.bfloat16, dynamic_ap_info=None, memref='timed_kernel/hx_170', memsetref='timed_kernel/hx_170_set', shape_register=None, bass_ap=None)
E   Current READ AP: PhysicalAccessPattern(ap=[[1536, 128], [1, 128]], offset=0, dtype=dt.bfloat16, dynamic_ap_info=None, memref='timed_kernel/hx_170', memsetref='timed_kernel/hx_170_set', shape_register=None, bass_ap=None)
E   Shadow view of prior WRITE:2450
E   Shadow view of current READ:26
E   Prior Instruction Traceback:
E     File "test_sim_stack_bertb_ebf_cerebras.py", line 1161, in test_tile_stack_bertb_ebf_cerebras
E       _rtest()
E     File "test_sim_stack_bertb_ebf_cerebras.py", line 867, in test_tile_stack_bertb_ebf_cerebras
E       _ret = tile_stack_bertb_ebf_cerebras_kernel(tc, ins, outs)
E     File "src/main.py:15, in tile_stack_bertb_ebf_cerebras_kernel
E       schedule__run(tc, ins, outs)
E     File "src/schedule.py:38, in schedule__run
E       schedule__cerebras(k, n, pid)
E     File "src/schedule.py:112, in schedule__cerebras
E       n = cerebras_project__emit(k, n)
E     File "src/cerebras/project.py:20, in cerebras_project__emit
E       nc.vector.tensor_copy(dst, t["hand_all"][:].rearrange("p r c q -> p c r q")).then_inc(s.dve, 1)
E   Current Instruction Traceback:
E     File "test_sim_stack_bertb_ebf_cerebras.py", line 1161, in test_tile_stack_bertb_ebf_cerebras
E       _rtest()
E     File "test_sim_stack_bertb_ebf_cerebras.py", line 867, in test_tile_stack_bertb_ebf_cerebras
E       _ret = tile_stack_bertb_ebf_cerebras_kernel(tc, ins, outs)
E     File "src/main.py:15, in tile_stack_bertb_ebf_cerebras_kernel
E       schedule__run(tc, ins, outs)
E     File "src/schedule.py:38, in schedule__run
E       schedule__cerebras(k, n, pid)
E     File "src/schedule.py:112, in schedule__cerebras
E       n = cerebras_project__emit(k, n)
E     File "src/cerebras/project.py:37, in cerebras_project__emit
E       common_mm__accumulate(nc, ps, [(t["hx"][:, c, 128 * i : 128 * i + 128], w.tensor[:, c, :]) for c in range(6)], start=False).then_inc(s.pe, 1)
E     File "src/common/mm.py:3, in common_mm__accumulate
E       op = nc.tensor.matmul(out, lhsT, rhs, start=start and i == 0, stop=stop and i == len(pairs) - 1)
E   caused by RuntimeError: in instruction I-4775: OpDebugInfo(OpDebugInfoData { op_name: None, tensorizer_id: None, filename: Some("tile_stack_bertb_ebf_cerebras.py"), lineno: Some(218), bass_funcname: Some("common_mm__accumulate"), kernel_name: Some("test_tile_stack_bertb_ebf_cerebras:timed_kernel"), 
E   (The other workers' errors are in this exception's `raised`, and on stderr.)
1 failed
~~~

## Why

In src/cerebras/project.py, DVE copies hand_all into hx at line 20 and raises s.dve. PE reads hand_all directly for k and q, then waits for n.dve + 1 at line 33 before the v products read hx. The changed kernel passed; with line 33 alone removed, worker 1 raised RaceCondition between that DVE copy and a PE matmul on hx. This isolates the hx order only, not the bank 4 move of vec.transpose in src/schedule.py, the bytes of ba2 and bqk2, or the order of the weight folding in src/cerebras/fold.py.

To carry away: both passing versions had PE wait for the producing engines' counts before reading the tile made from hand_all (DVE and ACT for hT before, DVE for hx after), and the version without the hx wait failed.

Read before the verdict: src/schedule.py:28-107, src/common/vec.py:1-60, src/bertb/ffn.py:1-75, src/bertb/norms.py:1-70, src/bertb/plan.py:1-76, src/ebf/plan.py:6-84, src/cerebras/plan.py:1-66, src/common/stream.py:1-75, src/ebf/taps.py:1-70, src/bertb/attend.py:8-87.
